# Will this change to a Trainium2 kernel pass its check?

The kernel runs 3 model parts in a row (eva02, sana, gemma270) on the 8 cores of one Trainium2 chip. It is written with Tile and Bass and kept as a source tree under src/, which a build step joins into one file. The check builds it, runs it in the instruction-level simulator with the race detector on, and compares the outputs with a reference. The source before the change passes.

## The change

~~~diff
--- a/src/gemma270/ffn.py
+++ b/src/gemma270/ffn.py
@@ -47,8 +47,7 @@
     m.pe.wait(L.parts_at)
     m.bank_wait(3)
     for i in range(8):
-        part = L.parts[:, i, :].rearrange("p (k r b) -> p b r k", k=C.KT, b=2)
-        inst = m.nc.tensor.matmul(m.psum.bank(3, ROWS), m.const["eye"], part, start=i == 0, stop=i == 7)
+        inst = m.nc.tensor.matmul(m.psum.bank(3, ROWS), m.const["eye"], L.parts[:, i, :], start=i == 0, stop=i == 7)
     L.sum_at = m.pe.mark(inst)
 def residual_rows(m, L):
     m.dve.wait(L.all_at)
@@ -60,13 +59,14 @@
     m.bank_free(L.xrow_at, 4)
 def finish(m, L):
     v, dve = m.nc.vector, m.dve
-    total = m.psum.bank(3, ROWS).rearrange("p (n k) -> p n k", k=C.KT)
+    total = m.psum.bank(3, ROWS)
     m.act.wait(L.sum_at)
-    by_row = total.rearrange("p n k -> p k n").unsqueeze(3).to_broadcast([128, C.KT, N, C.KT])
-    squared = m.act.mark(m.nc.scalar.activation(L.wide.rearrange("p k (n j) -> p k n j", n=N), by_row, ACT.Square, bias=m.const["zero"][:, 0:1]))
+    by_row = total.rearrange("p (k r b) -> p k b r", k=C.KT, b=2).unsqueeze(4).to_broadcast([128, C.KT, 2, 8, C.KT])
+    squared = m.act.mark(m.nc.scalar.activation(L.wide.rearrange("p k (b r j) -> p k b r j", b=2, r=8), by_row, ACT.Square, bias=m.const["zero"][:, 0:1]))
     dve.wait(squared)
-    gain = L.one_plus[:, 15 : 15 + C.KT].unsqueeze(1).to_broadcast([128, N, C.KT])
-    gained = dve.mark(v.tensor_tensor(L.fin, total, gain, OP.mult))
+    gain = L.one_plus[:, 15 : 15 + C.KT].unsqueeze(1).unsqueeze(2).to_broadcast([128, 2, 8, C.KT])
+    by_seq = total.rearrange("p (k r b) -> p b r k", k=C.KT, b=2)
+    gained = dve.mark(v.tensor_tensor(L.fin.rearrange("p (b r) k -> p b r k", b=2), by_seq, gain, OP.mult))
     m.bank_free(gained, 3)
     ready = rms.by_row(m, L.rrow[0:ROWS, :], [L.wide[:, k, :] for k in range(C.KT)], C.D, 2, squared)
     m.pe.wait(gained)
--- a/src/sana/layer.py
+++ b/src/sana/layer.py
@@ -13,12 +13,11 @@
     beside_state()
 def from_state(m, L, cols, rows, beside_norm):
     project.begin(m, L, rows, 0, 1)
-    mix.shares(m, L, lambda: project.begin(m, L, rows, 2))
     ffn.clear_old(m, L)
-    project.project(m, L)
+    project.project(m, L, rows)
     back = beside_norm()
     project.turned(m, L, cols)
-    m.stream.hold("s_down1", m.exchange.sent["s_hT"])
+    m.stream.hold("s_down2", m.exchange.sent["s_hT"])
     m.preload("Gelu_apprx_tanh")
     back()
     ffn.up(m, L, cols)
--- a/src/sana/mix.py
+++ b/src/sana/mix.py
@@ -1,5 +1,5 @@
 from concourse import mybir
-from src.common import turn
+from src.common import turn, warm
 from src.sana import config as C
 OP = mybir.AluOpType
 def trade(m, L):
@@ -10,7 +10,8 @@
         inst = m.nc.vector.tensor_reduce(L.total, L.shares.rearrange("p r c -> p c r"), mybir.AxisListType.X, OP.add)
     L.state_at = m.exchange.spread("state", L.state, L.total, [m.dve.mark(inst)], repeat="R p c -> S p (R c)")
     m.stream.hold("s_up2", m.exchange.sent["state"])
-def shares(m, L, behind):
+PIECES = ((0, 2), (2, 4), (4, 6), (6, 9))
+def shares(m, L):
     v, t = m.nc.vector, m.nc.tensor
     m.pe.wait(L.state_at, L.qT_at)
     for j in range(4):
@@ -21,16 +22,17 @@
             inst = t.matmul(m.psum.bank(j)[:, at], L.qT[rows, g, :], L.state[rows, at], start=True, stop=True)
     sums = m.psum.banks(0, 4)[:, :, 0 : C.STATE].rearrange("p j (g e) -> p j g e", e=C.WITH_SUM)
     m.dve.wait(m.pe.mark(inst))
+    warm.keep(m, 5, 4)
     m.dve.wait(m.dve.mark(v.tensor_scalar(L.den, sums[:, :, :, C.HEAD], C.MIX_EPS, None, OP.add)))
     m.dve.wait(m.dve.mark(v.reciprocal(L.den, L.den)))
     out = L.mix.rearrange("p (g j e) -> p j g e", j=4, e=C.HEAD)
     L.mixT_at = []
-    for i, (a, b) in enumerate(((0, 2), (2, 4), (4, 6), (6, 9))):
+    for i, (a, b) in enumerate(PIECES):
         over, bank = L.den[:, :, a:b].unsqueeze(3).to_broadcast([128, 4, b - a, C.HEAD]), 4 + i % 2
         mark = m.dve.mark(v.tensor_tensor(out[:, :, a:b, :], sums[:, :, a:b, 0 : C.HEAD], over, OP.mult))
         turned = turn.blocks(m, bank, [L.mix[:, k * 128 : (k + 1) * 128] for k in range(a, b)], [mark])
         src = m.psum.half_words(bank, (b - a) * 128).rearrange("p (k t) -> p k t", t=128)
         L.mixT_at += [turn.out_plain(m, m.act, L.mixT[:, a:b, :], src, bank, turned)] * (b - a)
-    m.bank_free(mark, 0, 1, 2, 3)
-    behind()
+        m.bank_free(mark if b == C.KT else None, 0, 1, 2, 3)
+        yield
 
--- a/src/sana/project.py
+++ b/src/sana/project.py
@@ -1,7 +1,7 @@
 from concourse import mybir
 from src.common import dense, turn
 from src.common.norm import Moments
-from src.sana import config as C
+from src.sana import config as C, mix
 OP = mybir.AluOpType
 BANKS = (6, 7, 0)
 def begin(m, L, rows, *chunks):
@@ -10,13 +10,25 @@
         spans = [(lo, hi) for lo, hi in ((a, min(b, C.Y_WIDTH)), (C.Y_WIDTH, b)) if lo < hi]
         y = [(lo - a, m.const["eye"], L.y0[:, lo % C.Y_WIDTH : lo % C.Y_WIDTH + hi - lo]) for lo, hi in spans]
         dense.begin(m, BANKS[c], C.CHUNK, rows.row("sana_b_o", a, b), *y)
-def project(m, L):
+def tiles(m, L, c, ks):
+    w, last = m.stream.use(f"s_o{c}"), ks[-1] == C.KT - 1
+    done = dense.group(m, BANKS[c], C.CHUNK, lambda k: L.mixT[:, k, :], lambda k: w[:, k, :], ks, None, lambda k: L.mixT_at[k], first=False, last=last)
+    if last:
+        m.stream.done(f"s_o{c}", done)
+    return done
+def project(m, L, rows):
+    pieces = mix.shares(m, L)
+    next(pieces)
+    for a, b in mix.PIECES[:-1]:
+        next(pieces)
+        tiles(m, L, 0, range(a, b))
+    next(pieces, None)
     L.m2, L.x1_at = Moments(m, L.shelf, "s_m2", C.CHUNKS), []
     for c, bank in enumerate(BANKS):
-        w = m.stream.use(f"s_o{c}")
         a, b = c * C.CHUNK, (c + 1) * C.CHUNK
-        done = dense.group(m, bank, C.CHUNK, lambda k: L.mixT[:, k, :], lambda k: w[:, k, :], range(C.KT), None, lambda k: L.mixT_at[k], first=False)
-        m.stream.done(f"s_o{c}", done)
+        done = tiles(m, L, c, range(C.KT) if c else range(*mix.PIECES[-1]))
+        if c == 0:
+            begin(m, L, rows, 2)
         eps = m.const["eps_sana"] if c == C.CHUNKS - 1 else None
         L.x1_at.append((a, L.m2.leave(c, m.psum.bank(bank, C.CHUNK), L.x1[:, a:b], done, eps)))
         m.bank_free(L.x1_at[-1][1], bank)
~~~

## Review

The diff turns mix.shares into a generator, adds warm.keep(m, 5, 4), replaces the hold on s_down1 by s_down2, and passes None to m.bank_free. Where in src/ are these functions and the stream's hold, use and done defined, and who calls them?

~~~text
$ grep -rnE 'def (keep|bank_free|bank_wait|hold|use|done|begin|group|blocks|out_plain|half_words|leave|turned|clear_old|preload|spread|mark|wait|banks?)\(|warm\.|stream\.hold|mix\.|KT =|CHUNKS? =' src
src/sana/mix.py:12:    m.stream.hold("s_up2", m.exchange.sent["state"])
src/sana/mix.py:26:    out = L.mix.rearrange("p (g j e) -> p j g e", j=4, e=C.HEAD)
src/sana/config.py:3:KT = D // 128
src/sana/config.py:4:CHUNK = 384
src/sana/config.py:5:CHUNKS = D // CHUNK
src/sana/config.py:8:HID_KT = -(-HID // 128)
src/sana/norm_in.py:10:def turned(m, L, cols, y0_at):
src/sana/layer.py:11:    mix.total(m, L, mix.trade(m, L))
src/sana/layer.py:16:    mix.shares(m, L, lambda: project.begin(m, L, rows, 2))
src/sana/layer.py:21:    m.stream.hold("s_down1", m.exchange.sent["s_hT"])
src/sana/project.py:7:def begin(m, L, rows, *chunks):
src/sana/project.py:23:def turned(m, L, cols):
src/sana/ffn.py:5:def clear_old(m, L):
src/sana/qkv.py:10:def begin(m, rows, *which):
src/common/turn.py:4:def blocks(m, bank, sources, after=()):
src/common/turn.py:24:def out_plain(m, lane, dst, src, bank, after):
src/common/norm.py:25:    def leave(self, i, view, out, after, eps=None):
src/common/warm.py:1:def keep(m, bank, count, *after):
src/common/arena.py:52:    def bank(self, b, cols=512):
src/common/arena.py:54:    def banks(self, b, n):
src/common/arena.py:56:    def half_words(self, b, cols=1024):
src/common/stream.py:34:    def use(self, name, part=0):
src/common/stream.py:43:    def done(self, name, mark):
src/common/stream.py:45:    def hold(self, name, *marks):
src/common/order.py:2:def blocks(t):
src/common/machine.py:12:    def mark(self, inst):
src/common/machine.py:19:    def wait(self, *marks):
src/common/machine.py:71:    def preload(self, function):
src/common/machine.py:73:    def bank_wait(self, bank):
src/common/machine.py:75:    def bank_free(self, mark, *banks):
src/common/dense.py:1:def group(m, bank, cols, lhs, rhs, tiles, bias=None, ready=lambda k: None, first=True, last=True):
src/common/dense.py:13:def begin(m, bank, cols, *terms):
src/common/dense.py:19:def turned(m, bank, lhs, rhs, tiles, ks, ready=lambda k: None):
src/common/exchange.py:28:    def spread(self, name, out, in_, after, **pattern):
src/gemma270/config.py:5:KT = D // 128
src/gemma270/attend.py:77:    L.mix_at = dve.mark(v.tensor_tensor(L.mix.rearrange("p (h f) b -> p b f h", f=2), L.past, L.fresh, OP.add))
src/eva02/config.py:4:KT = D // 128
src/eva02/config.py:6:CHUNK = 448
src/eva02/config.py:7:HID_CHUNKS = HID // CHUNK
src/eva02/config.py:8:HID_KT = -(-HID // 128)
(47 lines in all)
~~~

The grep showed bank_wait and bank_free at src/common/machine.py:73-75, mark and wait at lines 12 and 19, and one layer.py caller of mix.shares, at line 16. The holds it lists are mix.py:12 and layer.py:21. How does bank_free treat a None mark, what does bank_wait wait for, and which engines do the lanes stand for?

~~~text
$ cat -n src/common/machine.py | sed -n '1,80p'
1	from contextlib import contextmanager
2	from concourse import mybir
3	from src.common import arena
4	class Lane:
5	    def __init__(self, tc, engine, name):
6	        self.e = engine
7	        self.sem = tc.alloc_semaphore(f"{name}_count")
8	        self.n, self.seen, self.section = 0, {}, None
9	    def enter(self, section):
10	        self.n, self.section = 0, section
11	        self.seen = {k: v for k, v in self.seen.items() if k[1] is None}
12	    def mark(self, inst):
13	        inst.then_inc(self.sem, 1)
14	        self.n += 1
15	        return (self.sem, self.n, self.section)
16	    @property
17	    def so_far(self):
18	        return (self.sem, self.n, self.section)
19	    def wait(self, *marks):
20	        for m in marks:
21	            if isinstance(m, list):
22	                self.wait(*m)
23	            elif m is not None and m[2] in (None, self.section):
24	                sem, value, section = m
25	                key = (id(sem), section)
26	                if self.seen.get(key, 0) < value:
27	                    self.e.wait_ge(sem, value)
28	                    self.seen[key] = value
29	class Batch:
30	    def __init__(self, tc, name):
31	        self.sem = tc.alloc_semaphore(name)
32	        self.n = 0
33	    def add(self, lane, out, in_):
34	        lane.e.dma_start(out=out, in_=in_).then_inc(self.sem, 16)
35	        self.n += 16
36	    @property
37	    def all(self):
38	        return (self.sem, self.n, None)
39	class Machine:
40	    def __init__(self, tc, ins):
41	        nc = tc.nc
42	        self.tc, self.nc, self.ins = tc, nc, ins
43	        self.pe = Lane(tc, nc.tensor, "pe")
44	        self.act = Lane(tc, nc.scalar, "act")
45	        self.dve = Lane(tc, nc.vector, "dve")
46	        self.pool = Lane(tc, nc.gpsimd, "pool")
47	        self.sp = Lane(tc, nc.sync, "sp")
48	        self.lanes = (self.pe, self.act, self.dve, self.pool, self.sp)
49	        self.sbuf = arena.Sbuf(nc)
50	        self.psum = arena.Psum(nc)
51	        self.const = {}
52	        self.stream = None
53	        self.exchange = None
54	    @contextmanager
55	    def section(self, name):
56	        done = {}
57	        for lane in self.lanes:
58	            lane.enter(name)
59	        self.psum.free = [None] * 8
60	        before = {i.name for i in self.nc.all_instructions()}
61	        with self.tc.tile_critical(name=name, done=done):
62	            self.also, self.named = {}, []
63	            yield self
64	            body = [i for i in self.nc.all_instructions() if i.name not in before]
65	            mine = [*self.sbuf.touched(body), self.psum.t[:], *self.named]
66	            for lane in self.lanes[:4]:
67	                if lane.n:
68	                    done[(lane.sem, lane.n)] = mine
69	            for (sem, value, _), tensors in self.also.items():
70	                done[(sem, value)] = tensors
71	    def preload(self, function):
72	        self.nc.scalar.preload_act_table(getattr(mybir.ActivationFunctionType, function))
73	    def bank_wait(self, bank):
74	        self.pe.wait(self.psum.free[bank])
75	    def bank_free(self, mark, *banks):
76	        for b in banks:
77	            self.psum.free[b] = mark
~~~

machine.py:23 skips a None mark and lines 75-77 store whatever mark is given, so banks 0 to 3 carry no wait between pieces of mix.shares. Does mix.py wait on banks before its matmuls at lines 20-22, and on which engine does each write or read of L.den, L.mix and L.mixT run?

~~~text
$ cat -n src/sana/mix.py | sed -n '1,40p'
1	from concourse import mybir
2	from src.common import turn
3	from src.sana import config as C
4	OP = mybir.AluOpType
5	def trade(m, L):
6	    return m.exchange.spread("shares", L.shares, L.part, [L.part_at], rearrange="R p (S c) -> S p R c")
7	def total(m, L, got):
8	    m.dve.wait(got)
9	    with m.nc.allow_low_precision("the sum is fp32, the result is a matmul operand"):
10	        inst = m.nc.vector.tensor_reduce(L.total, L.shares.rearrange("p r c -> p c r"), mybir.AxisListType.X, OP.add)
11	    L.state_at = m.exchange.spread("state", L.state, L.total, [m.dve.mark(inst)], repeat="R p c -> S p (R c)")
12	    m.stream.hold("s_up2", m.exchange.sent["state"])
13	def shares(m, L, behind):
14	    v, t = m.nc.vector, m.nc.tensor
15	    m.pe.wait(L.state_at, L.qT_at)
16	    for j in range(4):
17	        m.bank_wait(j)
18	    for g in range(C.GROUPS):
19	        for j in range(4):
20	            rows, at = slice(32 * j, 32 * j + 32), slice(g * C.WITH_SUM, (g + 1) * C.WITH_SUM)
21	            inst = t.matmul(m.psum.bank(j)[:, at], L.qT[rows, g, :], L.state[rows, at], start=True, stop=True)
22	    sums = m.psum.banks(0, 4)[:, :, 0 : C.STATE].rearrange("p j (g e) -> p j g e", e=C.WITH_SUM)
23	    m.dve.wait(m.pe.mark(inst))
24	    m.dve.wait(m.dve.mark(v.tensor_scalar(L.den, sums[:, :, :, C.HEAD], C.MIX_EPS, None, OP.add)))
25	    m.dve.wait(m.dve.mark(v.reciprocal(L.den, L.den)))
26	    out = L.mix.rearrange("p (g j e) -> p j g e", j=4, e=C.HEAD)
27	    L.mixT_at = []
28	    for i, (a, b) in enumerate(((0, 2), (2, 4), (4, 6), (6, 9))):
29	        over, bank = L.den[:, :, a:b].unsqueeze(3).to_broadcast([128, 4, b - a, C.HEAD]), 4 + i % 2
30	        mark = m.dve.mark(v.tensor_tensor(out[:, :, a:b, :], sums[:, :, a:b, 0 : C.HEAD], over, OP.mult))
31	        turned = turn.blocks(m, bank, [L.mix[:, k * 128 : (k + 1) * 128] for k in range(a, b)], [mark])
32	        src = m.psum.half_words(bank, (b - a) * 128).rearrange("p (k t) -> p k t", t=128)
33	        L.mixT_at += [turn.out_plain(m, m.act, L.mixT[:, a:b, :], src, bank, turned)] * (b - a)
34	    m.bank_free(mark, 0, 1, 2, 3)
35	    behind()
~~~

The diff calls warm.keep with bank 5 and count 4, moves ffn.clear_old ahead of mix.shares, and uses dense.group with first and last. What do src/common/warm.py and turn.py contain for bank waits and marks?

~~~text
$ grep -rnE 'bank_wait|bank_free|\.wait\(|\.mark\(|matmul\(|transpose\(|def |return|start=|half_words' src/common
src/common/turn.py:4:def blocks(m, bank, sources, after=()):
src/common/turn.py:5:    m.pe.wait(m.const["eye_at"], *after)
src/common/turn.py:6:    m.bank_wait(bank)
src/common/turn.py:7:    out = m.psum.half_words(bank)
src/common/turn.py:10:        inst = m.nc.tensor.transpose(out[0:n, i * 128 : i * 128 + src.shape[0]], src, m.const["eye"][0 : src.shape[0], 0 : src.shape[0]])
src/common/turn.py:11:    return m.pe.mark(inst)
src/common/turn.py:12:def out_scaled(m, lane, bank, pieces, after):
src/common/turn.py:13:    lane.wait(after)
src/common/turn.py:16:        src = m.psum.half_words(bank)[rows[0] if rows else slice(0, 128), at : at + dst.shape[1]]
src/common/turn.py:21:        marks.append(lane.mark(inst))
src/common/turn.py:22:    m.bank_free(marks[-1], bank)
src/common/turn.py:23:    return marks
src/common/turn.py:24:def out_plain(m, lane, dst, src, bank, after):
src/common/turn.py:25:    lane.wait(after)
src/common/turn.py:27:    mark = lane.mark(inst)
src/common/turn.py:28:    m.bank_free(mark, bank)
src/common/turn.py:29:    return mark
src/common/turn.py:30:def normalized(m, moments, x, x_at, z, out, pieces, scale, bias, again=()):
src/common/turn.py:40:    return [marks[k] for k in sorted(marks)]
src/common/norm.py:5:def over_root(m, out, x, eps, after, scale=1.0):
src/common/norm.py:6:    m.act.wait(after, m.const["ones_at"])
src/common/norm.py:7:    root = m.act.mark(m.nc.scalar.activation(out, x, ACT.Sqrt, bias=eps, scale=scale))
src/common/norm.py:8:    m.dve.wait(root)
src/common/norm.py:9:    return m.dve.mark(m.nc.vector.reciprocal(out, out))
src/common/norm.py:11:    def __init__(self, m, shelf, name, pieces):
src/common/norm.py:16:    def piece(self, i, view, *after):
src/common/norm.py:17:        self.m.dve.wait(*after)
src/common/norm.py:18:        self.last = self.m.dve.mark(self.m.nc.vector.bn_stats(self.stats[:, i, :], view))
src/common/norm.py:19:        return self.last
src/common/norm.py:20:    def close(self, eps):
src/common/norm.py:22:        m.dve.wait(self.last)
src/common/norm.py:23:        self.joined = m.dve.mark(v.bn_aggr(self.mv, self.stats.rearrange("p a b -> p (a b)")))
src/common/norm.py:25:    def leave(self, i, view, out, after, eps=None):
src/common/norm.py:29:        self.m.act.wait(seen)
src/common/norm.py:30:        return self.m.act.mark(self.m.nc.scalar.copy(out, view))
src/common/norm.py:31:    def rows(self, out, in_, *after):
src/common/norm.py:32:        self.m.dve.wait(self.ready, *after)
src/common/norm.py:33:        return self.m.dve.mark(self.m.nc.vector.tensor_scalar(out, in_, self.mv[:, 0:1], self.rstd, OP.subtract, OP.mult))
src/common/warm.py:1:def keep(m, bank, count, *after):
src/common/warm.py:2:    m.pe.wait(*after)
(194 lines in all)
~~~

mix.py:16-17 waits on banks 0 to 3, and turn.py:6 waits on banks 4 and 5, but the cut listing of src/common shows only warm.py:1-2. What does the rest of warm.py do about bank 5?

~~~text
$ grep -rnE '^ .*|^def .*' src/common/warm.py
1:def keep(m, bank, count, *after):
2:    m.pe.wait(*after)
3:    m.bank_wait(bank)
4:    for _ in range(count):
5:        inst = m.nc.tensor.matmul(m.psum.bank(bank), m.const["hot"][:, 0, :], m.const["spare_row"], start=True, stop=True)
6:    m.bank_free(m.pe.mark(inst), bank)
~~~

The earlier grep put ffn.clear_old at src/sana/ffn.py:5, and the layer hunk runs it ahead of mix.shares instead of behind it. What does clear_old write, on which engine, and which waits guard it before and after the move?

~~~text
$ cat -n src/sana/ffn.py | sed -n '1,60p'
1	from concourse import mybir
2	from src.common import dense
3	from src.sana import config as C
4	ACT = mybir.ActivationFunctionType
5	def clear_old(m, L):
6	    for g in range(2):
7	        m.dve.mark(m.nc.vector.memset(L.hidT[0 : C.OLD, g, C.HID_KT - 1, :], 0.0))
8	def up(m, L, cols):
9	    L.hidT_at = [[None] * C.HID_KT for _ in range(2)]
10	    for g, tokens in enumerate((L.hT, L.hT_peer)):
11	        for c, (a, b) in enumerate(C.UP):
12	            w = m.stream.use(f"s_up{c}")
13	            bank = (4 * g + c) % 4
14	            tiles = [slice(x, x + 128) for x in range(0, b - a - 127, 128)]
15	            if tiles[-1].stop < b - a:
16	                tiles.append(slice(b - a - 128, b - a))
17	            ready = lambda k: L.h2T_at[k] if g == 0 else L.peer_at
18	            done = dense.turned(m, bank, lambda k, t: w[:, k, t], lambda k: tokens[:, k, :], tiles, range(C.KT), ready)
19	            if g == 1:
20	                m.stream.done(f"s_up{c}", done)
21	            m.act.wait(done, cols.ready)
22	            for i in range(len(tiles)):
23	                k = a // 128 + i
24	                rows = slice(C.OLD if k == C.HID_KT - 1 else 0, 128)
25	                src = m.psum.bank(bank)[rows, i * 128 : (i + 1) * 128]
26	                bias = cols.col("sana_b_mup", k)[rows, :]
27	                L.hidT_at[g][k] = m.act.mark(m.nc.scalar.activation(L.hidT[rows, g, k, :], src, ACT.Gelu_apprx_tanh, bias=bias, scale=1.0))
28	            m.bank_free(L.hidT_at[g][k], bank)
29	def down(m, L, rows, g, c, base, tiles=range(C.HID_KT)):
30	    cols, own, last = slice(c * C.CHUNK, (c + 1) * C.CHUNK), g == 0, tiles[-1] == C.HID_KT - 1
31	    if own and tiles[0] == 0:
32	        dense.begin(m, base + c, C.CHUNK, rows.row("sana_b_mdown", c * C.CHUNK, (c + 1) * C.CHUNK))
33	    rhs = lambda k: m.stream.use_all(f"s_down{k // 3}", C.D)[:, k % 3, cols]
34	    mark = dense.group(m, base + c, C.CHUNK, lambda k: L.hidT[:, g, k, :], rhs, tiles, None, lambda k: L.hidT_at[g][k], first=not own, last=not own)
35	    if own and last and c == 2:
36	        for i in range(4):
37	            m.stream.done(f"s_down{i}", mark)
38	    return mark
~~~

warm.py:3 waits on bank 5 and line 6 frees it with a PE mark; the cut results do not list every caller. ffn.py:5-7 writes L.hidT with no wait, so its DVE place decides. Where does src/ place hidT, qT, den, mixT, hot and spare_row?

~~~text
$ grep -rnE 'hidT|\bqT\b|mixT|\bspare_row\b|"hot"|\bden\b|s_down|s_o[0-9{]|one_plus|L\.wide|\bfin\b|L\.mix\b' src
src/sana/mix.py:21:            inst = t.matmul(m.psum.bank(j)[:, at], L.qT[rows, g, :], L.state[rows, at], start=True, stop=True)
src/sana/mix.py:24:    m.dve.wait(m.dve.mark(v.tensor_scalar(L.den, sums[:, :, :, C.HEAD], C.MIX_EPS, None, OP.add)))
src/sana/mix.py:25:    m.dve.wait(m.dve.mark(v.reciprocal(L.den, L.den)))
src/sana/mix.py:26:    out = L.mix.rearrange("p (g j e) -> p j g e", j=4, e=C.HEAD)
src/sana/mix.py:27:    L.mixT_at = []
src/sana/mix.py:29:        over, bank = L.den[:, :, a:b].unsqueeze(3).to_broadcast([128, 4, b - a, C.HEAD]), 4 + i % 2
src/sana/mix.py:31:        turned = turn.blocks(m, bank, [L.mix[:, k * 128 : (k + 1) * 128] for k in range(a, b)], [mark])
src/sana/mix.py:33:        L.mixT_at += [turn.out_plain(m, m.act, L.mixT[:, a:b, :], src, bank, turned)] * (b - a)
src/sana/layer.py:21:    m.stream.hold("s_down1", m.exchange.sent["s_hT"])
src/sana/project.py:16:        w = m.stream.use(f"s_o{c}")
src/sana/project.py:18:        done = dense.group(m, bank, C.CHUNK, lambda k: L.mixT[:, k, :], lambda k: w[:, k, :], range(C.KT), None, lambda k: L.mixT_at[k], first=False)
src/sana/project.py:19:        m.stream.done(f"s_o{c}", done)
src/sana/plan.py:14:        self.mixT = w.put("mixT", [128, C.KT, 128], BF16)
src/sana/plan.py:17:        self.den = w.put("den", [128, 4, C.GROUPS], FP32)
src/sana/plan.py:23:        self.qT = w2.put("qT", [128, C.KT, 128], BF16)
src/sana/plan.py:26:        self.hidT = w3.put("hidT", [128, 2, C.HID_KT, 128], BF16)
src/sana/plan.py:43:        out.append(Load(f"s_down{i}", [(0, [128, 3, C.D], ktiles(w["mdown"][i * 384 : (i + 1) * 384, :], 0, C.D))]))
src/sana/plan.py:45:    out.append(Load("s_down3", tail))
src/sana/ffn.py:7:        m.dve.mark(m.nc.vector.memset(L.hidT[0 : C.OLD, g, C.HID_KT - 1, :], 0.0))
src/sana/ffn.py:9:    L.hidT_at = [[None] * C.HID_KT for _ in range(2)]
src/sana/ffn.py:27:                L.hidT_at[g][k] = m.act.mark(m.nc.scalar.activation(L.hidT[rows, g, k, :], src, ACT.Gelu_apprx_tanh, bias=bias, scale=1.0))
src/sana/ffn.py:28:            m.bank_free(L.hidT_at[g][k], bank)
src/sana/ffn.py:33:    rhs = lambda k: m.stream.use_all(f"s_down{k // 3}", C.D)[:, k % 3, cols]
src/sana/ffn.py:34:    mark = dense.group(m, base + c, C.CHUNK, lambda k: L.hidT[:, g, k, :], rhs, tiles, None, lambda k: L.hidT_at[g][k], first=not own, last=not own)
src/sana/ffn.py:37:            m.stream.done(f"s_down{i}", mark)
src/sana/qkv.py:61:            mark = m.act.mark(m.nc.scalar.activation(L.qT[:, c * 3 + t, :], src, ACT.Relu, bias=cols.col("sana_b_q", c * 3 + t), scale=1.0))
src/common/warm.py:5:        inst = m.nc.tensor.matmul(m.psum.bank(bank), m.const["hot"][:, 0, :], m.const["spare_row"], start=True, stop=True)
src/common/consts.py:20:    c["hot"] = shelf.put("hot", [128, 4, 128], BF16)
src/common/consts.py:21:    c["spare_row"] = c["hot"].rearrange("p a b -> p (a b)")
src/common/consts.py:32:    hot = c["hot"]
src/common/consts.py:57:        return self.m.const["hot"][:, part // 32, :], self.t[:, col + a : col + b]
src/gemma270/tables.py:7:    dve.mark(v.tensor_scalar(L.one_plus, c[:, 0:20], 1.0, None, OP.add))
src/gemma270/tables.py:14:def one_plus(L, i, n):
src/gemma270/tables.py:15:    return L.one_plus[:, 5 * i : 5 * i + 5].unsqueeze(2).to_broadcast([128, 5, n])
src/gemma270/project.py:13:            inst = t.matmul(m.psum.bank(2)[:, 2 * j : 2 * j + 2], w[:, j * 128 : (j + 1) * 128], L.mix[:, k, :], start=k == 0, stop=k == 7)
src/gemma270/project.py:19:    gained = dve.mark(v.tensor_tensor(L.y, ps.rearrange("p (k b) -> p k b", b=2), tables.one_plus(L, 1, 2), OP.mult))
src/gemma270/plan.py:16:        put(one_plus=(FP32, 20), gain=(FP32, 5, 2), rot=(FP32, 2, 5, 2))
src/gemma270/plan.py:24:        put(part=(BF16, C.KT, n), xs=(FP32, n, C.KT), fin=(BF16, n, C.KT), wide=(BF16, C.KT, n * C.KT), rrow=(FP32, 1), xrow=(FP32, 128), rows=(BF16, 128))
src/gemma270/ffn.py:10:    gain = L.one_plus[:, 10 : 10 + C.KT].unsqueeze(1).unsqueeze(3).to_broadcast([128, 8, C.KT, 2])
src/gemma270/ffn.py:66:    squared = m.act.mark(m.nc.scalar.activation(L.wide.rearrange("p k (n j) -> p k n j", n=N), by_row, ACT.Square, bias=m.const["zero"][:, 0:1]))
(57 lines in all)
~~~

In dispute is the memory of L.hidT, whose memset at ffn.py:7 no longer follows the DVE work of mix.shares. What does src/sana/layer.py, which the diff edits, show of the order of clear_old and mix.shares?

~~~text
$ cat -n src/sana/layer.py | sed -n '1,50p'
1	from src.common import pair
2	from src.sana import config as C, ffn, mix, norm_in, project, qkv
3	def to_state(m, L, cols, rows, y0_at, beside_norm, beside_state):
4	    qkv.begin(m, rows, ("k", 2), ("v", 0))
5	    back = beside_norm()
6	    norm_in.turned(m, L, cols, y0_at)
7	    back()
8	    m.dve.mark(m.nc.vector.memset(L.part, 0.0))
9	    qkv.keys(m, L, rows)
10	    qkv.values(m, L, rows)
11	    mix.total(m, L, mix.trade(m, L))
12	    qkv.queries(m, L, cols)
13	    beside_state()
14	def from_state(m, L, cols, rows, beside_norm):
15	    project.begin(m, L, rows, 0, 1)
16	    mix.shares(m, L, lambda: project.begin(m, L, rows, 2))
17	    ffn.clear_old(m, L)
18	    project.project(m, L)
19	    back = beside_norm()
20	    project.turned(m, L, cols)
21	    m.stream.hold("s_down1", m.exchange.sent["s_hT"])
22	    m.preload("Gelu_apprx_tanh")
23	    back()
24	    ffn.up(m, L, cols)
25	    m.preload("Sqrt")
26	    L.sums = sums = pair.Sums(m, "s_part", L.part_peer, L.sent)
27	    rounded = []
28	    for c, (lane, (a, b)) in enumerate(zip((m.act, m.dve, m.act), C.SPANS)):
29	        rounded.append(sums.round(lane, 4 + c, a, b, ffn.down(m, L, rows, 1, c, 4)))
30	        if c == 1:
31	            sums.send(0, b, *rounded)
32	    sums.send(a, b, rounded[2])
33	    ffn.down(m, L, rows, 0, 0, 0)
34	def finish(m, L, rows):
35	    third = lambda *tiles: ffn.down(m, L, rows, 0, 2, 0, range(*tiles))
36	    add = lambda c: pair.finish(m, L.x1, L.y, c, *C.SPANS[c], L.sums.add(c, *C.SPANS[c]))
37	    ffn.down(m, L, rows, 0, 1, 0)
38	    third(0, 6)
39	    L.y_at += [add(0), add(1)]
40	    third(6, 9)
41	    yield
42	    third(9, 12)
43	    yield
44	    L.y_at.append(add(2))
45	    yield
~~~

The grep placed hidT at src/sana/plan.py:26 in w3, qT at line 23 in w2, mixT and den in w, and hot at consts.py:20. Do the windows w, w2 and w3 overlap, and which bytes does the memset on the last k tile of hidT share with which tiles?

~~~text
$ cat -n src/sana/plan.py | sed -n '1,60p'
1	from src.common.arena import BF16, FP32, Shelf, region_start
2	from src.common.stream import Load, ktiles
3	from src.sana import config as C
4	Y0_AT = 27904
5	class Plan:
6	    def __init__(self, m, y0):
7	        self.y0, self.y_at = y0, []
8	        assert y0.tensor.manual_sbuf_range[0] == region_start("work") + Y0_AT
9	        w = Shelf(m.sbuf, "s", "work")
10	        self.z = w.put("z", [128, C.D], BF16)
11	        self.hT = w.put("hT", [128, C.KT, 128], BF16)
12	        self.x1 = w.put("x1", [128, C.D], FP32)
13	        self.mix = w.put("mix", [128, C.D], BF16)
14	        self.mixT = w.put("mixT", [128, C.KT, 128], BF16)
15	        self.part = w.put("part", [128, 8 * C.SHARE], FP32)
16	        self.total = w.put("total", [128, C.SHARE], BF16)
17	        self.den = w.put("den", [128, 4, C.GROUPS], FP32)
18	        self.shelf = w
19	        mark = w.at + 1024
20	        w2 = Shelf(m.sbuf, "s", "work", mark)
21	        self.k = w2.put("k", [128, C.D], BF16)
22	        self.v = w2.put("v", [128, C.HEADS, C.WITH_SUM], BF16)
23	        self.qT = w2.put("qT", [128, C.KT, 128], BF16)
24	        assert w2.at <= Y0_AT, w2.at
25	        w3 = Shelf(m.sbuf, "s", "work", mark)
26	        self.hidT = w3.put("hidT", [128, 2, C.HID_KT, 128], BF16)
27	        self.y = w3.put("y", [128, C.D], BF16)
28	        self.sent = w3.put("sent", [128, C.D], BF16)
29	        assert w3.at <= Y0_AT, w3.at
30	        self.hT_peer = m.exchange.box("s_hT_peer", [128, C.KT, 128], BF16)
31	        self.part_peer = m.exchange.box("s_part_peer", [128, C.D], BF16)
32	        self.shares = m.exchange.box("s_shares", [128, 8, C.SHARE], FP32)
33	        self.state = m.exchange.box("s_state", [128, 8 * C.SHARE], BF16)
34	def loads(ins):
35	    w = {k: ins["sana_w_" + k] for k in ("q", "k", "v", "o", "mup", "mdown")}
36	    out = []
37	    for n in "kvqo":
38	        for c in range(C.CHUNKS):
39	            out.append(Load(f"s_{n}{c}", [(0, [128, C.KT, C.CHUNK], ktiles(w[n], c * C.CHUNK, (c + 1) * C.CHUNK))]))
40	    for c, (a, b) in enumerate(C.UP):
41	        out.append(Load(f"s_up{c}", [(0, [128, C.KT, b - a], ktiles(w["mup"], a, b))]))
42	    for i in range(3):
43	        out.append(Load(f"s_down{i}", [(0, [128, 3, C.D], ktiles(w["mdown"][i * 384 : (i + 1) * 384, :], 0, C.D))]))
44	    tail = [(0, [128, 2, C.D], ktiles(w["mdown"][1152:1408, :], 0, C.D)), (2 * C.D, [128, 1, C.D], ktiles(w["mdown"][C.HID - 128 :, :], 0, C.D))]
45	    out.append(Load("s_down3", tail))
46	    return out
~~~

The sana constants KT, CHUNK and HID_KT came from src/sana/config.py lines 3-8; GROUPS, which sizes den in the grep, OLD, which bounds the partitions of the memset of hidT, and STATE were not shown. Which values do they and the constants behind k, v, qT and hidT have?

~~~text
$ cat -n src/sana/config.py | sed -n '1,40p'
1	D, HID, HEADS, HEAD = 1152, 2880 // 2, 36, 32
2	EPS, MIX_EPS = 1e-5, 1e-6
3	KT = D // 128
4	CHUNK = 384
5	CHUNKS = D // CHUNK
6	SPANS = tuple((c * CHUNK, (c + 1) * CHUNK) for c in range(CHUNKS))
7	UP = [(a, min(a + CHUNK, HID)) for a in range(0, HID, CHUNK)]
8	HID_KT = -(-HID // 128)
9	OLD = 128 * HID_KT - HID
10	WITH_SUM = HEAD + 1
11	GROUPS = HEADS // 4
12	STATE = GROUPS * WITH_SUM
13	SHARE = -(-STATE // 8)
14	Y_WIDTH = 1024
~~~

plan.py:19-26 puts hidT and k, v, qT from the same mark: k takes 1152*2=2304 bytes, v 36*33*2=2376, so qT is bytes 4680-6984 before padding; memset g=1 is 23*256=5888 to 6144. Open: the qT race, the five-dimensional ACT view, the hold. How do stream.py's hold, use and done order s_down2, s_o0 and their queues?

~~~text
$ cat -n src/common/stream.py | sed -n '1,75p'
1	from src.common import arena
2	from src.common.arena import BF16
3	def ktiles(w, a, b, rows=None):
4	    lo, hi = rows or (0, w.shape[0])
5	    return w[lo:hi, a:b].rearrange("(k p) n -> p k n", p=128)
6	class Load:
7	    def __init__(self, name, parts):
8	        self.name, self.parts = name, parts
9	        self.ready = self.freed = self.slot = None
10	        self.after = ()
11	class Stream:
12	    def __init__(self, m):
13	        self.m = m
14	        ring = m.sbuf.place("ring", [128, arena.SLOTS, arena.SLOT_BYTES // 2], BF16, "ring", 0)
15	        self.slots = [ring[:, i, :] for i in range(arena.SLOTS)]
16	        self.sems = [m.tc.alloc_semaphore(f"slot{i}") for i in range(arena.SLOTS)]
17	        self.level = [0] * arena.SLOTS
18	        self.loads, self.issued, self.by_name = [], 0, {}
19	    def plan(self, loads):
20	        for load in loads:
21	            i = len(self.loads)
22	            load.slot = i % arena.SLOTS
23	            self.level[load.slot] += 16 * len(load.parts)
24	            load.ready = (self.sems[load.slot], self.level[load.slot], None)
25	            self.loads.append(load)
26	            self.by_name[load.name] = load
27	    def view(self, load, part):
28	        at, shape, _ = load.parts[part]
29	        n = 1
30	        for d in shape[1:]:
31	            n *= d
32	        flat = self.slots[load.slot][0 : shape[0], at : at + n]
33	        return flat if len(shape) == 2 else flat.rearrange("p (a b) -> p a b", b=shape[2])
34	    def use(self, name, part=0):
35	        load = self.by_name[name]
36	        self.m.pe.wait(load.ready)
37	        return self.view(load, part)
38	    def use_all(self, name, n):
39	        load = self.by_name[name]
40	        self.m.pe.wait(load.ready)
41	        tiles = sum(shape[1] for _, shape, _ in load.parts)
42	        return self.slots[load.slot][:, 0 : tiles * n].rearrange("p (k n) -> p k n", n=n)
43	    def done(self, name, mark):
44	        self.by_name[name].freed = mark
45	    def hold(self, name, *marks):
46	        self.by_name[name].after = marks
47	    def issue(self, upto=None):
48	        lane = self.m.sp
49	        while self.issued < len(self.loads):
50	            i = self.issued
51	            load = self.loads[i]
52	            if i >= arena.SLOTS:
53	                lane.wait(self.loads[i - arena.SLOTS].freed)
54	            lane.wait(*load.after)
55	            for part, (_, _, source) in enumerate(load.parts):
56	                lane.e.dma_start(out=self.view(load, part), in_=source).then_inc(self.sems[load.slot], 16)
57	            self.issued += 1
58	            if load.name == upto:
59	                return
~~~

stream.py:45-58 makes a hold one more SP wait ahead of that load's DMA, and plan.py:42-45 lists s_down2 after s_down1, so the later hold blocks fewer loads. Still open is the ACT view of five dimensions in gemma270/ffn.py. What limit on access-pattern dimensions do the library sources state?

~~~text
$ grep -rnE '(max|MAX|at most|up to|limit|exceed|too many)[^#]{0,40}(dims?\b|DIMS?\b|dimension|ndim)|(dims?|ndim|len\([a-z_.]*ap\))\s*(<=|>)\s*[3-6]' lib/concourse
(library or docs, not printed)
~~~

That search settled no limit for an ACT view, so the five-dimensional one stays open as a possible refusal. The qT race rests on plan.py:19-26, mix.py:15-23 and ffn.py:5-7. Does the check report the memset against the reads of qT?

## Verdict

1. The change moves ffn.clear_old ahead of mix.shares, splits shares into pieces, adds warm.keep, moves a hold and reshapes a gemma view.
2. Memory: plan.py:19-26 starts w2 and w3 at one mark. k has 1152*2=2304 bytes and v 36*33*2=2376, so qT spans 4680 to 6984 before any padding. ffn.py:7 clears hidT tile 11 of g=1, bytes (12+11)*256=5888 to 6144, partitions 0-95: inside qT.
3. Before, the DVE memset followed mix.py:23, where DVE waits for the last PE matmul reading qT (line 21). Now it precedes that wait. ffn.py:7 has no wait of its own, and every mark PE awaits at mix.py:15-17 predates the memset. Nothing orders memset and qT reads: a data race, and zeros may enter qT. qkv.py:61 writes qT on ACT; its order with the memset was not read.
4. Bank 5: warm.py:3 and 6 wait and free; turn.py:6 waits. Closed.
5. Banks 0-3: None is stored between pieces, but tiles 0-5 use bank 6, and project.begin for bank 0 follows the last mark. Closed.
6. Hold: stream.py:54 delays s_down2 onward, later than s_down1. A cycle is unlikely; the exchange was not read.
7. The five-dimensional ACT view may be refused; its limit was not found. Open, weighed below the race.

Forecast: data race.

## The check

~~~text
tile_stack_eva02_sana_gemma270.py: 43 modules, 2047 lines
E   concourse.bass_interp.WorkerRaceCondition: Worker process crashed during simulation: 3 (exit code 1), 8 (exit code 1)
E   Worker 3 raised bass_rust.RaceCondition: Single-core race (core 2)
E   WRITE(timed_kernel/s_hidT_148) without proper synchronization with prior op WRITE(timed_kernel/s_qT_147) which is Activation instruction #108, but this WRITE is only synchronized with Activation instructions through #103.
E   Prior Instruction I-3780 : ACT Activation out=[dt.bfloat16@timed_kernel/s_qT_147_set+512:[[1152, 128], [1, 128]]] in=[dt.float32@banks_set+640:[[4096, 128], [1, 128]], dt.float32@timed_kernel/c_cols_s_211_set+40:[[57, 128], [1, 1]], 1, 0] func=ActivationFunctionType.Relu  update:S[act_count]++1 layer=timed_kernel
E   Current Instruction I-3829 : DVE Memset out=[dt.uint32@timed_kernel/s_hidT_148_set+1472:[[1536, 96], [1, 64]]] mode=Const constant=0  update:S[dve_count]++1 layer=timed_kernel
E   Prior WRITE AP: PhysicalAccessPattern(ap=[[1152, 128], [1, 128]], offset=512, dtype=dt.bfloat16, dynamic_ap_info=None, memref='timed_kernel/s_qT_147', memsetref='timed_kernel/s_qT_147_set', shape_register=None, bass_ap=None)
E   Current WRITE AP: PhysicalAccessPattern(ap=[[1536, 96], [1, 64]], offset=1472, dtype=dt.uint32, dynamic_ap_info=None, memref='timed_kernel/s_hidT_148', memsetref='timed_kernel/s_hidT_148_set', shape_register=None, bass_ap=None)
E   Shadow view of prior WRITE:1551
E   Shadow view of current WRITE:1609
E   Prior Instruction Traceback:
E     File "test_sim_stack_eva02_sana_gemma270.py", line 1161, in test_tile_stack_eva02_sana_gemma270
E       _rtest()
E     File "test_sim_stack_eva02_sana_gemma270.py", line 867, in test_tile_stack_eva02_sana_gemma270
E       _ret = tile_stack_eva02_sana_gemma270_kernel(tc, ins, outs)
E     File "src/main.py:12, in tile_stack_eva02_sana_gemma270_kernel
E       schedule__program(tc, ins, outs)
E     File "src/schedule.py:78, in schedule__program
E       sana_layer__to_state(m, S, scols, rows, E.y_at, beside_norm, lambda: gemma270_tables__build(m, G, gcols))
E     File "src/sana/layer.py:12, in sana_layer__to_state
E       sana_qkv__queries(m, L, cols)
E     File "src/sana/qkv.py:61, in sana_qkv__queries
E       mark = m.act.mark(m.nc.scalar.activation(L.qT[:, c * 3 + t, :], src, sana_qkv__ACT.Relu, bias=cols.col("sana_b_q", c * 3 + t), scale=1.0))
E   Current Instruction Traceback:
E     File "test_sim_stack_eva02_sana_gemma270.py", line 1161, in test_tile_stack_eva02_sana_gemma270
E       _rtest()
E     File "test_sim_stack_eva02_sana_gemma270.py", line 867, in test_tile_stack_eva02_sana_gemma270
E       _ret = tile_stack_eva02_sana_gemma270_kernel(tc, ins, outs)
E     File "src/main.py:12, in tile_stack_eva02_sana_gemma270_kernel
E       schedule__program(tc, ins, outs)
E     File "src/schedule.py:79, in schedule__program
E       sana_layer__from_state(m, S, scols, rows, lambda: turn_keys((4, 5, 6, 7), (7, 1, 2, 3), m.dve, m.dve, m.dve, m.dve))
E     File "src/sana/layer.py:16, in sana_layer__from_state
E       sana_ffn__clear_old(m, L)
E     File "src/sana/ffn.py:7, in sana_ffn__clear_old
E       m.dve.mark(m.nc.vector.memset(L.hidT[0 : sana_config__OLD, g, sana_config__HID_KT - 1, :], 0.0))
E   caused by RuntimeError: in instruction I-3829: OpDebugInfo(OpDebugInfoData { op_name: None, tensorizer_id: None, filename: Some("tile_stack_eva02_sana_gemma270.py"), lineno: Some(1695), bass_funcname: Some("sana_ffn__clear_old"), kernel_name: Some("test_tile_stack_eva02_sana_gemma270:timed_kernel"), 
E   (The other workers' errors are in this exception's `raised`, and on stderr.)
1 failed
~~~

## Finding the cause

Not against the reads: the printed message reports the memset of hidT racing with the qT write at src/sana/qkv.py:61, at uint32 offset 1472, which is byte 1472*4=5888. In the changed src/sana/project.py, which DVE waits and marks stand between mix.shares, the end of project and the turned call?

~~~text
$ cat -n src/sana/project.py | sed -n '1,60p'
1	from concourse import mybir
2	from src.common import dense, turn
3	from src.common.norm import Moments
4	from src.sana import config as C, mix
5	OP = mybir.AluOpType
6	BANKS = (6, 7, 0)
7	def begin(m, L, rows, *chunks):
8	    for c in chunks:
9	        a, b = c * C.CHUNK, (c + 1) * C.CHUNK
10	        spans = [(lo, hi) for lo, hi in ((a, min(b, C.Y_WIDTH)), (C.Y_WIDTH, b)) if lo < hi]
11	        y = [(lo - a, m.const["eye"], L.y0[:, lo % C.Y_WIDTH : lo % C.Y_WIDTH + hi - lo]) for lo, hi in spans]
12	        dense.begin(m, BANKS[c], C.CHUNK, rows.row("sana_b_o", a, b), *y)
13	def tiles(m, L, c, ks):
14	    w, last = m.stream.use(f"s_o{c}"), ks[-1] == C.KT - 1
15	    done = dense.group(m, BANKS[c], C.CHUNK, lambda k: L.mixT[:, k, :], lambda k: w[:, k, :], ks, None, lambda k: L.mixT_at[k], first=False, last=last)
16	    if last:
17	        m.stream.done(f"s_o{c}", done)
18	    return done
19	def project(m, L, rows):
20	    pieces = mix.shares(m, L)
21	    next(pieces)
22	    for a, b in mix.PIECES[:-1]:
23	        next(pieces)
24	        tiles(m, L, 0, range(a, b))
25	    next(pieces, None)
26	    L.m2, L.x1_at = Moments(m, L.shelf, "s_m2", C.CHUNKS), []
27	    for c, bank in enumerate(BANKS):
28	        a, b = c * C.CHUNK, (c + 1) * C.CHUNK
29	        done = tiles(m, L, c, range(C.KT) if c else range(*mix.PIECES[-1]))
30	        if c == 0:
31	            begin(m, L, rows, 2)
32	        eps = m.const["eps_sana"] if c == C.CHUNKS - 1 else None
33	        L.x1_at.append((a, L.m2.leave(c, m.psum.bank(bank, C.CHUNK), L.x1[:, a:b], done, eps)))
34	        m.bank_free(L.x1_at[-1][1], bank)
35	def turned(m, L, cols):
36	    m.act.wait(cols.ready)
37	    m.dve.wait(cols.ready)
38	    pieces = [((0, 1, 2), 4, m.act), ((3, 4, 5), 5, m.dve), ((6, 7, 8), 6, m.act)]
39	    L.h2T_at = turn.normalized(m, L.m2, L.x1, L.x1_at, L.z, L.hT, pieces, lambda k: cols.col("sana_g_m", k), lambda k: cols.col("sana_b_m", k))
40	    L.peer_at = m.exchange.to_peer("s_hT", L.hT_peer, L.hT, [L.h2T_at[5], L.h2T_at[8]])
~~~

project.py:19-39 shows mix.shares, with its DVE wait at mix.py:23 in the unchanged file, run before project ends, and turned giving pieces 3-5 to DVE afterwards. Moving clear_old behind project looks possible. How do dense.begin and dense.group treat bank waits, start, stop and last when c=0 is split into pieces?

~~~text
$ cat -n src/common/dense.py | sed -n '1,40p'
1	def group(m, bank, cols, lhs, rhs, tiles, bias=None, ready=lambda k: None, first=True, last=True):
2	    t = m.nc.tensor
3	    out = m.psum.bank(bank, cols)
4	    if first:
5	        m.bank_wait(bank)
6	    for i, k in enumerate(tiles):
7	        m.pe.wait(ready(k))
8	        inst = t.matmul(out, lhs(k), rhs(k), start=first and i == 0, stop=last and bias is None and i == len(tiles) - 1, skip_group_check=not (first and last))
9	    if bias is not None:
10	        hot, row = bias
11	        inst = t.matmul(out, hot, row, start=False, stop=last, skip_group_check=not (first and last))
12	    return m.pe.mark(inst)
13	def begin(m, bank, cols, *terms):
14	    m.bank_wait(bank)
15	    (hot, row), *others = terms
16	    m.nc.tensor.matmul(m.psum.bank(bank, cols), hot, row, start=True, stop=False, skip_group_check=True)
17	    for at, lhs, rhs in others:
18	        m.nc.tensor.matmul(m.psum.bank(bank)[:, at : at + rhs.shape[1]], lhs, rhs, start=False, stop=False, skip_group_check=True)
19	def turned(m, bank, lhs, rhs, tiles, ks, ready=lambda k: None):
20	    m.bank_wait(bank)
21	    for i, tile in enumerate(tiles):
22	        for j, k in enumerate(ks):
23	            m.pe.wait(ready(k))
24	            w = lhs(k, tile)
25	            out = m.psum.bank(bank)[0 : w.shape[1], i * 128 : (i + 1) * 128]
26	            inst = m.nc.tensor.matmul(out, w, rhs(k), start=j == 0, stop=j == len(ks) - 1)
27	    return m.pe.mark(inst)
~~~

dense.py:4-8 and 13-18 wait on the bank when a group opens and stop only at last, so the split c=0 group closes once, on bank 6. With clear_old behind project, which DVE mark issued by turn.normalized is awaited by PE before ffn.down could read hidT?

~~~text
$ cat -n src/common/turn.py | sed -n '1,41p'
1	from concourse import mybir
2	OP = mybir.AluOpType
3	ACT = mybir.ActivationFunctionType
4	def blocks(m, bank, sources, after=()):
5	    m.pe.wait(m.const["eye_at"], *after)
6	    m.bank_wait(bank)
7	    out = m.psum.half_words(bank)
8	    for i, src in enumerate(sources):
9	        n = src.shape[1]
10	        inst = m.nc.tensor.transpose(out[0:n, i * 128 : i * 128 + src.shape[0]], src, m.const["eye"][0 : src.shape[0], 0 : src.shape[0]])
11	    return m.pe.mark(inst)
12	def out_scaled(m, lane, bank, pieces, after):
13	    lane.wait(after)
14	    marks = []
15	    for at, dst, scale, bias, *rows in pieces:
16	        src = m.psum.half_words(bank)[rows[0] if rows else slice(0, 128), at : at + dst.shape[1]]
17	        if lane is m.act:
18	            inst = m.nc.scalar.activation(dst, src, ACT.Identity, bias=bias, scale=scale)
19	        else:
20	            inst = m.nc.vector.tensor_scalar(dst, src, scale, bias, OP.mult, OP.add)
21	        marks.append(lane.mark(inst))
22	    m.bank_free(marks[-1], bank)
23	    return marks
24	def out_plain(m, lane, dst, src, bank, after):
25	    lane.wait(after)
26	    inst = m.nc.scalar.copy(dst, src) if lane is m.act else m.nc.vector.tensor_copy(dst, src)
27	    mark = lane.mark(inst)
28	    m.bank_free(mark, bank)
29	    return mark
30	def normalized(m, moments, x, x_at, z, out, pieces, scale, bias, again=()):
31	    marks, done = {}, []
32	    for ks, _, _ in pieces:
33	        a, b = ks[0] * 128, ks[-1] * 128 + 128
34	        done.append(moments.rows(z[:, a:b], x[:, a:b], *(mark for at, mark in x_at if at < b)))
35	    for (ks, bank, lane), ready in zip(pieces, done):
36	        turned = blocks(m, bank, [z[:, k * 128 : (k + 1) * 128] for k in ks], [ready])
37	        places = [(i, k) for i, k in enumerate(ks)] + [(ks.index(b), k) for b, k in again if b in ks]
38	        got = out_scaled(m, lane, bank, [(i * 128, out[:, k, :], scale(k), bias(k)) for i, k in places], turned)
39	        marks |= {k: mark for (_, k), mark in zip(places, got)}
40	    return [marks[k] for k in sorted(marks)]
~~~

turn.py:32-36 issues moments.rows after project and passes its marks to blocks, where PE waits for them at line 5; norm.py:33 puts those rows on DVE, so a memset placed ahead of them precedes later PE reads. Does the check pass with clear_old behind project?

The message names the DVE memset of ffn.clear_old (src/sana/ffn.py:7) on hidT, byte 1472*4=5888, against the ACT write of qT at src/sana/qkv.py:61. plan.py:19-26 starts both windows at one mark, so the last k tile of hidT for g=1 lies in qT. DVE was synchronized with ACT through #103, the write is #108. Before the change mix.shares ran first: PE waits for L.qT_at at its start, and DVE then waits for the PE mark of the last matmul that reads qT. The change removed the shares line from src/sana/layer.py and runs it inside project.project, behind clear_old, so the memset precedes that DVE wait and also lacks an order with the qT reads.

~~~diff
--- a/src/sana/layer.py
+++ b/src/sana/layer.py
@@ -13,8 +13,8 @@
     beside_state()
 def from_state(m, L, cols, rows, beside_norm):
     project.begin(m, L, rows, 0, 1)
+    project.project(m, L, rows)
     ffn.clear_old(m, L)
-    project.project(m, L, rows)
     back = beside_norm()
     project.turned(m, L, cols)
     m.stream.hold("s_down2", m.exchange.sent["s_hT"])
~~~

The memset follows the DVE wait of mix.shares, which comes after PE's wait for qT and its reads, and precedes the DVE rows that PE awaits in turned. The race should vanish and the check likely passes; the five-dimensional ACT view in gemma270/ffn.py and the hold remain unproven.

~~~text
tile_stack_eva02_sana_gemma270.py: 43 modules, 2047 lines
Relative error of output 0 in the simulator: 4.547e-03
Relative error of output 1 in the simulator: 4.136e-03
Relative error of output 2 in the simulator: 5.522e-03
1 passed
~~~

The fix was run again with one part left out at a time (lines of the changed kernel):
- src/sana/layer.py:16: needed; without it: E   AttributeError: 'sana_plan__Plan' object has no attribute 'm2'. Did you mean: 'm1'?
- src/sana/layer.py:17: needed; without it: E   concourse.bass_interp.WorkerRaceCondition: Worker process crashed during simulation: 1 (exit code 1), 2 (exit code 1), 3 (exit code 1), 4 (exit code 1), 5 (exit code 1), 6 (exit code 1), 7 (exit c

## Why

src/sana/plan.py starts the window of k, v, qT and that of hidT at one mark; the last k tile of hidT for g=1 lies inside qT. The change put ffn.clear_old ahead of mix.shares, so its DVE memset lost its place behind DVE's wait for the PE matmuls, which run after PE's wait for L.qT_at. RaceCondition named the memset against the ACT write of qT at src/sana/qkv.py:61: DVE was synchronized through Activation #103, the write was #108. With only clear_old moved behind project.project, the check passed. The missing order with the PE reads follows from the source; the printed runs do not isolate it.

In the source before the change and in the mended one the memset followed that DVE wait and the check passed; in the changed source it preceded the wait and raced.

Read before the verdict: src/common/machine.py:1-80, src/sana/mix.py:1-40, src/sana/ffn.py:1-60, src/sana/layer.py:1-50, src/sana/plan.py:1-60, src/sana/config.py:1-40, src/common/stream.py:1-75.
